# Will this change to a Trainium2 kernel pass its check?

The kernel runs 3 model parts in a row (whispe, codegen350, persimmon) on the 8 cores of one Trainium2 chip. It is written with Tile and Bass and kept as a source tree under src/, which a build step joins into one file. The check builds it, runs it in the instruction-level simulator with the race detector on, and compares the outputs with a reference. The source before the change passes.

## The change

~~~diff
--- a/src/common/banks.py
+++ b/src/common/banks.py
@@ -9,7 +9,7 @@
     "w.up": (2, 2), "w.down": (2, 4, 0, 2), "w.total": (0, 0), "w.down_trail": (2, 4),
     "c.turn": 2, "c.project": 3, "c.swap": 3, "c.values": 5,
     "c.up": (0, 2), "c.attend": {"s": (4, 5), "st": (4, 5), "av": 6, "row": 6},
-    "c.down": (4, 2, 0, 2), "c.total": (0, 6),
+    "c.down": (4, 2, 0, 2), "c.total": (0, 0),
     "p.turn": 4, "p.up": 0, "p.down": (4, 6, 0, 2), "p.total": (4, 6),
 }
 class Banks:
--- a/src/common/ffn.py
+++ b/src/common/ffn.py
@@ -16,17 +16,20 @@
         for first in range(0, self.hid.shape[1], group):
             ps = [k.banks.f32(f"{self.name}{i}", self.bank + first // per + i) for i in range(group // per)]
             at = [ps[i // per][:, 0, n * (i % per) : n * (i % per + 1)] for i in range(group)]
-            for kb in range(blocks):
-                if self.before and first == 0:
+            order = [(kb, i) for kb in range(blocks) for i in range(group)]
+            if first:
+                order = [(kb, i) for i in range(group) for kb in range(blocks)]
+            for kb, i in order:
+                if self.before and first == 0 and i == 0:
                     self.before(kb)
-                for i, m in enumerate(range(first, first + group)):
-                    k.nc.tensor.matmul(
-                        at[i], lhsT=self.w[:, kb, PARTS * m : PARTS * (m + 1)], rhs=h[:, :, kb, :],
-                        start=kb == 0 and i % per == 0, stop=kb == blocks - 1, skip_group_check=per > 1,
-                    )
-                    if kb == blocks - 1 and i % per == per - 1:
-                        self.ready += [(m - d, at[i - d]) for d in reversed(range(per))]
-                    yield
+                m = first + i
+                k.nc.tensor.matmul(
+                    at[i], lhsT=self.w[:, kb, PARTS * m : PARTS * (m + 1)], rhs=h[:, :, kb, :],
+                    start=kb == 0 and i % per == 0, stop=kb == blocks - 1, skip_group_check=per > 1,
+                )
+                if kb == blocks - 1 and i % per == per - 1:
+                    self.ready += [(m - d, at[i - d]) for d in reversed(range(per))]
+                yield
     def step(self, count):
         for _ in range(count):
             next(self.products, None)
--- a/src/persimmon/ffn_up.py
+++ b/src/persimmon/ffn_up.py
@@ -9,18 +9,21 @@
 def run(k):
     nc, z, split = k.nc, hidden(k, "e.h1", 32), "p (s j t) -> p s j t"
     relu, hid = k.take("p.relu"), [k.take(f"p.hid{i}") for i in range(2)]
-    for first in range(0, 8, 4):
-        ps = [k.banks.f32("p_up", PLAN["p.up"] + first // 2 + i) for i in range(2)]
-        at = [ps[i // 2][:, 0, 256 * (i % 2) : 256 * (i % 2 + 1)] for i in range(4)]
+    def product(ps, kb, m):
+        k.live["p.arrived"] = nc.tensor.matmul(
+            ps[:, 0, 256 * (m % 2) : 256 * (m % 2 + 1)], lhsT=block(k, 0, kb)[:, PARTS * m : PARTS * (m + 1)],
+            rhs=z[:, :, kb, :], start=kb == 0 and m % 2 == 0, stop=kb == 7, skip_group_check=True,
+        )
+    def square(ps, m):
+        pre, r = ps[:, 0, 256 * (m % 2) : 256 * (m % 2 + 1)], relu[:, m % 2, :].rearrange(split, s=8, t=SLICE)
+        nc.scalar.activation(out=r, in_=pre.rearrange(split, s=8, t=SLICE), func=ACT.Relu, bias=k["p.bias"][:, m : m + 1])
+        own = hid[m // 4][:, m % 4, :].rearrange("p (j s t) -> p s j t", s=8, t=SLICE)
+        nc.vector.tensor_tensor(out=own, in0=r, in1=r, op=ALU.mult)
+    for tiles in (range(4), range(4, 6), range(6, 8)):
+        ps = {m: k.banks.f32("p_up", PLAN["p.up"] + m // 2) for m in tiles[::2]}
         for kb in range(8):
-            for i in range(4):
-                m = first + i
-                k.live["p.arrived"] = nc.tensor.matmul(
-                    at[i], lhsT=block(k, 0, kb)[:, PARTS * m : PARTS * (m + 1)], rhs=z[:, :, kb, :],
-                    start=kb == 0 and i % 2 == 0, stop=kb == 7, skip_group_check=True,
-                )
-        for i in range(4):
-            m, r = first + i, relu[:, i % 2, :].rearrange(split, s=8, t=SLICE)
-            nc.scalar.activation(out=r, in_=at[i].rearrange(split, s=8, t=SLICE), func=ACT.Relu, bias=k["p.bias"][:, m : m + 1])
-            nc.vector.tensor_tensor(out=hid[m // 4][:, m % 4, :].rearrange("p (j s t) -> p s j t", s=8, t=SLICE), in0=r, in1=r, op=ALU.mult)
+            for m in tiles:
+                product(ps[m - m % 2], kb, m)
+        for m in tiles:
+            square(ps[m - m % 2], m)
 
--- a/src/schedule.py
+++ b/src/schedule.py
@@ -148,13 +148,13 @@
     p_fold.weights(k, (1,))
     add_constant()
     p_up.run(k)
+    w_hand.to_output(k, w.TRAIL, TRAIL, k["p.arrived"])
+    c_hand.to_output(k, c.LEAD, C_LEAD, k["p.arrived"])
+    p_down.run(k)
+    p_finish.run(k, 0)
     c_hand.total(k, c.TRAIL, C_TRAIL, PLAN["c.total"][1])
     c_hand.store(k, c.TRAIL)
     c_hand.to_rank0(k, c.TRAIL)
-    w_hand.to_output(k, w.TRAIL, TRAIL, k["p.arrived"])
-    c_hand.to_output(k, c.LEAD, C_LEAD, k["p.arrived"])
     c_hand.to_output(k, c.TRAIL, C_TRAIL)
-    p_down.run(k)
-    for half in range(2):
-        p_finish.run(k, half)
+    p_finish.run(k, 1)
 
~~~

## Review

The diff moves the calls of c_hand.total, store, to_rank0 and to_output for c.TRAIL in src/schedule.py behind p_down.run and p_finish.run(k, 0). This read is to show the order around the hunk and what c_hand, w_hand and p_finish are.

~~~text
$ cat -n src/schedule.py | sed -n '85,160p'
85	    lead.step(8)
86	    w_out.send(k, w.TRAIL, turn_trail, "e.h1", "w.hl1", shared=False)
87	    lead.run()
88	    k.stream.run_behind(p_plan.DOWN_LOADS[:2], k["w.arrived0"])
89	    w_out.keep(k, w.TRAIL)
90	    w_down.run(k, LEAD, PLAN["w.down"])
91	    for j in LEAD:
92	        w_down.send(k, j)
93	    trail.step(32)
94	    k.take("p.scaled")
95	    p_fold.weights(k, range(2, 6))
96	    trail.store()
97	    k.nc.scalar.preload_act_table_set(EXP_SET)
98	    k.take_rows("w.y", w.MINE)
99	    w_hand.total(k, w.LEAD, LEAD, PLAN["w.total"][0])
100	    c_norm.norm(k)
101	    w_down.run(k, TRAIL, PLAN["w.down_trail"])
102	    c_norm.send(k, PLAN["c.turn"])
103	def second_layer(k):
104	    fold = k.fold
105	    p_fold.weights(k, (6, 7, 0))
106	    w_hand.store(k, w.LEAD)
107	    c_attend.prepare(k)
108	    k.take_rows("c.y", c.MINE.stop)
109	    fold.step(8)
110	    add_constant = fold.turn()
111	    warm(k, PLAN["w.warm"], 12)
112	    c_qkv.project(k, PLAN["c.project"])
113	    k.stream.run_behind(p_plan.DOWN_LOADS[2:], k["c.arrived"])
114	    for j in TRAIL:
115	        w_down.send(k, j, k["c.arrived"])
116	    w_hand.to_rank0(k, w.LEAD)
117	    w_hand.to_output(k, w.LEAD, LEAD)
118	    lead, trail = (c_up.start(k, rows, bank) for rows, bank in zip((c.LEAD, c.TRAIL), PLAN["c.up"]))
119	    lead.step(4)
120	    c_qkv.turns(k, PLAN["c.swap"], lambda: lead.step(10))
121	    c_qkv.values(k, PLAN["c.values"])
122	    c_attend.maxima(k, 1, lambda: lead.step(4))
123	    c_attend.max_row(k, 1, nothing)
124	    c_attend.weights(k, 1, lambda: trail.step(3))
125	    c_attend.values(k, 1)
126	    trail.step(32)
127	    lead.store()
128	    trail.store()
129	    k.nc.scalar.preload_act_table_set(EXP_SET)
130	    c_attend.maxima(k, 0, nothing)
131	    c_down.run(k, 2)
132	    c_attend.max_row(k, 0, nothing)
133	    c_attend.weights(k, 0, nothing)
134	    c_down.run(k, 3)
135	    c_attend.values(k, 0)
136	    w_hand.total(k, w.TRAIL, TRAIL, PLAN["w.total"][1])
137	    w_hand.store(k, w.TRAIL)
138	    w_hand.to_rank0(k, w.TRAIL)
139	    c_hand.total(k, c.LEAD, C_LEAD, PLAN["c.total"][0])
140	    return add_constant
141	def third_layer(k, add_constant):
142	    p_norm.norm(k)
143	    c_down.run(k, 0)
144	    p_norm.send(k, PLAN["p.turn"])
145	    c_down.run(k, 1)
146	    c_hand.store(k, c.LEAD)
147	    c_hand.to_rank0(k, c.LEAD)
148	    p_fold.weights(k, (1,))
149	    add_constant()
150	    p_up.run(k)
151	    c_hand.total(k, c.TRAIL, C_TRAIL, PLAN["c.total"][1])
152	    c_hand.store(k, c.TRAIL)
153	    c_hand.to_rank0(k, c.TRAIL)
154	    w_hand.to_output(k, w.TRAIL, TRAIL, k["p.arrived"])
155	    c_hand.to_output(k, c.LEAD, C_LEAD, k["p.arrived"])
156	    c_hand.to_output(k, c.TRAIL, C_TRAIL)
157	    p_down.run(k)
158	    for half in range(2):
159	        p_finish.run(k, half)
~~~

Lines 150 to 159 show c_hand.total for TRAIL running before p_down.run in the old order; c_hand itself is not defined in those lines. This look at the top of src/schedule.py asks which modules c_hand, w_hand, p_finish and c_up name.

~~~text
$ cat -n src/schedule.py | sed -n '1,60p'
1	from src.codegen350 import attend as c_attend
2	from src.codegen350 import config as c
3	from src.codegen350 import down as c_down
4	from src.codegen350 import ffn_up as c_up
5	from src.codegen350 import hand_over as c_hand
6	from src.codegen350 import norm_in as c_norm
7	from src.codegen350 import plan as c_plan
8	from src.codegen350 import qkv as c_qkv
9	from src.codegen350 import rotary as c_rotary
10	from src.common import landing
11	from src.common.banks import PLAN
12	from src.common.norms import EXP_SET
13	from src.common.transpose import warm
14	from src.persimmon import down as p_down
15	from src.persimmon import ffn_up as p_up
16	from src.persimmon import finish as p_finish
17	from src.persimmon import fold as p_fold
18	from src.persimmon import norm_in as p_norm
19	from src.persimmon import plan as p_plan
20	from src.whispe import attend as w_attend
21	from src.whispe import config as w
22	from src.whispe import ffn_down as w_down
23	from src.whispe import ffn_up as w_up
24	from src.whispe import hand_over as w_hand
25	from src.whispe import norm_in as w_norm
26	from src.whispe import out_proj as w_out
27	from src.whispe import plan as w_plan
28	from src.whispe import qkv as w_qkv
29	STAGES = (
30	    "start", "w.norm", "w.qkv", "w.attend", "w.out", "w.up", "w.down", "w.hand", "c.norm", "w.late", "c.qkv", 
31	    "c.attend", "c.up", "c.down", "w.last", "c.hand", "p.norm", "c.late", "p.up", "p.down", "p.finish", "end",
32	)
33	LEAD, TRAIL = range(4), range(4, 6)
34	C_LEAD, C_TRAIL = range(2, 4), range(2)
35	def shards():
36	    return {**w_plan.SHARDS, **c_plan.SHARDS, **p_plan.SHARDS}
37	def buffers(tables):
38	    weights = [*w_plan.WEIGHTS, *c_plan.WEIGHTS, *p_plan.WEIGHTS]
39	    return [*tables, *landing.BUFFERS, *weights, *w_plan.WORK, *c_plan.WORK, *p_plan.WORK]
40	def load(k):
41	    group = []
42	    w_norm.load(k)
43	    for one in (w_qkv.load, w_out.load, w_hand.load, c_norm.load, c_hand.load, p_finish.load):
44	        one(k, group)
45	    k.nc.scalar.preload_act_table_set(EXP_SET)
46	    k.stream.run(w_plan.LOADS[:3])
47	    k.stream.small(k.nc.sync, group)
48	    k.stream.run(w_plan.LOADS[3:] + c_plan.LOADS)
49	    for one in (w_up.load, c_up.load, p_up.load):
50	        one(k)
51	    w_attend.prepare(k)
52	    k.take_rows("w.xl", w.MINE)
53	    k.consts.late()
54	def nothing():
55	    pass
56	def run(k):
57	    w_norm.run(k, w_qkv.Projections(k).step)
58	    k.stream.run(p_plan.UP_LOADS)
59	    k.local_rows(k["w.xl"], k.ins["whispe_x"], w.TILES)
60	    c_rotary.load(k)
~~~

Lines 5 and 16 name src/codegen350/hand_over.py and src/persimmon/finish.py as c_hand and p_finish. This read asks what the moved calls of c_hand read, write and allocate.

~~~text
$ cat -n src/codegen350/hand_over.py | sed -n '1,70p'
1	from src.common.finish import collect, copy_rows, reduce_rows
2	from src.common.finish import store as store_rows
3	from src.common.landing import partial
4	from src.common.params import row
5	def load(k, group):
6	    row(k, "c.bdn", k.ins["codegen350_b_down"], group)
7	def total(k, rows, tiles, bank):
8	    k.live[f"c.total{rows.start}"] = pair = k.banks.pair("c_sum", bank)
9	    reduce_rows(k, pair, [(j, partial(k, "e.got", 1024 * j, 1024)) for j in tiles], rows, "c.bdn", (k["w.y"],))
10	def store(k, rows):
11	    copy_rows(k, k["c.y"], k[f"c.total{rows.start}"], rows)
12	def to_rank0(k, rows):
13	    collect(k, k[f"e.c{rows.start}"], k["c.y"][rows, :])
14	def to_output(k, rows, tiles, after=None):
15	    store_rows(k, k[f"e.c{rows.start}"], k.outs[1], tiles.start, len(tiles), after)
~~~

The import line 16 of src/schedule.py names persimmon finish, whose half 0 now runs before c_hand.total of the trailing blocks. This read asks which tiles, banks and queues half 0 uses.

~~~text
$ cat -n src/persimmon/finish.py | sed -n '1,60p'
1	from src.common.banks import PLAN
2	from src.common.finish import collect, copy_rows, reduce_rows, store
3	from src.common.landing import partial
4	from src.common.params import row
5	from src.persimmon.config import FIRST, FIRST_COLUMN, ROWS, TILES
6	def load(k, group):
7	    row(k, "p.bdn", k.ins["persimmon_b_down"], group)
8	def run(k, half):
9	    y = k.live.get("p.y") or k.take("p.y")
10	    cols, pair = slice(1024 * half, 1024 * (half + 1)), k.banks.pair("p_sum", PLAN["p.total"][half])
11	    parts = [(FIRST + i, partial(k, "e.got", FIRST_COLUMN + 1024 * (TILES * half + i), 1024)) for i in range(TILES)]
12	    reduce_rows(k, pair, parts, ROWS, "p.bdn", (k["c.y"],), cols.start)
13	    copy_rows(k, y[:, cols], pair, ROWS)
14	    collect(k, k[f"e.p{half}"], y[ROWS, cols])
15	    store(k, k[f"e.p{half}"], k.outs[2][:, cols], 0, TILES, last=half == 1)
~~~

src/codegen350/hand_over.py line 11 fills k["c.y"] rows in store, and src/persimmon/finish.py line 12 passes k["c.y"] to reduce_rows for half 0. Does reduce_rows of src/common/finish.py read the rows of c.y that the moved c_hand.store(TRAIL) now writes later?

~~~text
$ cat -n src/common/finish.py | sed -n '1,60p'
1	from src.common.banks import WIDE
2	from src.common.order import behind
3	from src.common.params import add_row
4	from src.common.types import SLICE
5	ROW = 2048
6	def send_partial(k, got, part, after=None):
7	    k.exchange.scatter(got, part, "R (S t) c -> S (R t) c", after)
8	def reduce_rows(k, pair, parts, rows, bias, residuals, at=0):
9	    nc, sel, last = k.nc, k.consts.select, len(parts) - 1
10	    halves = [(slice(512 * n, 512 * (n + 1)), ps[rows, 0, :]) for n, ps in enumerate(pair)]
11	    for wide, out in halves:
12	        add_row(k, out, bias, slice(at + wide.start, at + wide.stop), start=True, stop=False)
13	        for one in residuals:
14	            nc.tensor.matmul(out, lhsT=k.consts.ident[:, rows], rhs=one[:, wide], start=False, stop=False)
15	    for i, (j, got) in enumerate(parts):
16	        for wide, out in halves:
17	            nc.tensor.matmul(out, lhsT=sel[:, j, rows], rhs=got[:, wide], start=False, stop=i == last)
18	def collect(k, box, rows):
19	    k.exchange.gather(box[:, :, :], rows, "R p c -> S R p c")
20	def copy_rows(k, out, pair, rows):
21	    k.nc.vector.tensor_copy(out=out[rows, :WIDE], in_=pair[0][rows, 0, :])
22	    k.nc.scalar.copy(out=out[rows, WIDE:], in_=pair[1][rows, 0, :])
23	def store(k, box, out, first, tiles, after=None, last=False):
24	    view = out.rearrange("(j r t) c -> j t r c", r=8, t=SLICE)
25	    for i in range(tiles):
26	        rows = box[:, i * SLICE : (i + 1) * SLICE, :].rearrange("r t c -> t r c")
27	        queue = (k.nc.sync, k.nc.scalar)[i % 2 if last else 0]
28	        dma = queue.dma_start(out=view[first + i], in_=rows, max_dma_last_dim=ROW)
29	        if after is not None:
30	            behind(k, dma, after, "keeps the queues free for an exchange")
~~~

src/common/finish.py line 14 reads all partitions of c.y through ident[:, ROWS], so half 0 takes the rows of c.y that ROWS names, now before the store of TRAIL. Which rows are ROWS, c.LEAD, c.TRAIL and MINE, who else uses c.y, e.got columns and their plan?

~~~text
$ grep -rnE '\bROWS\b *=|^(LEAD|TRAIL|MINE|FIRST|TILES|FIRST_COLUMN)\b.*=|MINE, |"c\.y"|def take_rows|"p\.y"|"e\.got"|"p\.hid|"p\.relu' src
src/schedule.py:33:LEAD, TRAIL = range(4), range(4, 6)
src/schedule.py:108:    k.take_rows("c.y", c.MINE.stop)
src/common/params.py:2:ROWS = {
src/common/landing.py:7:    Buffer("e.got", (128, 6144), BF16, "start", "end"),
src/common/kit.py:20:    def take_rows(self, name, used):
src/whispe/ffn_down.py:6:    send_partial(k, k["e.got"][:, 1024 * j : 1024 * (j + 1)], k[f"w.part{j}"][:], after)
src/whispe/config.py:2:TILES = TOKENS // 128
src/whispe/config.py:4:LEAD = slice(0, 64)
src/whispe/config.py:5:TRAIL = slice(64, 96)
src/whispe/config.py:6:MINE = 96
src/whispe/hand_over.py:9:    parts = [(j, partial(k, "e.got", 1024 * j, 1024)) for j in tiles]
src/persimmon/down.py:9:        pairs = [(k[f"p.hid{m // 4}"][:, m % 4, :], k[f"p.wdn{m // 2}"][:, m % 2, cols]) for m in range(8)]
src/persimmon/down.py:11:    k.pipeline.run("p_down", [k["p.hid0"], k["p.hid1"], *(k[f"p.wdn{i}"] for i in range(4))], jobs)
src/persimmon/down.py:14:        send_partial(k, k["e.got"][:, at : at + 1024], k[f"p.part{turn}"][:])
src/persimmon/ffn_up.py:11:    relu, hid = k.take("p.relu"), [k.take(f"p.hid{i}") for i in range(2)]
src/persimmon/config.py:2:TILES = TOKENS // 128
src/persimmon/config.py:3:FIRST = 2
src/persimmon/config.py:6:FIRST_COLUMN = 2048
src/persimmon/config.py:7:ROWS = slice(32, 64)
src/persimmon/plan.py:14:    Buffer("p.relu", (128, 2, 256), F32, "p.up", "p.up"),
src/persimmon/plan.py:15:    *(Buffer(f"p.hid{i}", (128, 4, 256), BF16, "p.up", "p.down") for i in range(2)),
src/persimmon/plan.py:17:    Buffer("p.y", (64, 2048), BF16, "p.down", "p.finish"),
src/persimmon/finish.py:9:    y = k.live.get("p.y") or k.take("p.y")
src/persimmon/finish.py:11:    parts = [(FIRST + i, partial(k, "e.got", FIRST_COLUMN + 1024 * (TILES * half + i), 1024)) for i in range(TILES)]
src/persimmon/finish.py:12:    reduce_rows(k, pair, parts, ROWS, "p.bdn", (k["c.y"],), cols.start)
src/codegen350/down.py:8:    send_partial(k, k["e.got"][:, 1024 * j : 1024 * (j + 1)], part[:])
src/codegen350/config.py:2:TILES = TOKENS // 128
src/codegen350/config.py:3:MINE = slice(0, 64)
src/codegen350/config.py:4:LEAD = slice(32, 64)
src/codegen350/config.py:5:TRAIL = slice(0, 32)
src/codegen350/norm_in.py:13:    turn_rows(k, "c_turn", bank, own, k["c.z"], MINE, lambda half: k.exchange.gather_blocks(to, own[:], half))
src/codegen350/hand_over.py:9:    reduce_rows(k, pair, [(j, partial(k, "e.got", 1024 * j, 1024)) for j in tiles], rows, "c.bdn", (k["w.y"],))
src/codegen350/hand_over.py:11:    copy_rows(k, k["c.y"], k[f"c.total{rows.start}"], rows)
src/codegen350/hand_over.py:13:    collect(k, k[f"e.c{rows.start}"], k["c.y"][rows, :])
src/codegen350/plan.py:33:    Buffer("c.y", (128, 1024), BF16, "w.late", "p.finish"),
~~~

The grep gives persimmon ROWS 32 to 64, equal to c LEAD, so rows 0 to 32 of c.y get values from c.TRAIL, and e.got columns 0 to 2048 feed C_TRAIL while persimmon begins at column 2048. Which rows does take_rows at src/common/kit.py line 20 clear for c.y with used 64?

~~~text
$ cat -n src/common/kit.py | sed -n '1,60p'
1	from dataclasses import dataclass, field
2	@dataclass
3	class Kit:
4	    tc: object
5	    nc: object
6	    ins: dict
7	    outs: list
8	    arena: object
9	    banks: object
10	    small: object
11	    stream: object = None
12	    exchange: object = None
13	    pipeline: object = None
14	    fold: object = None
15	    consts: object = None
16	    live: dict = field(default_factory=dict)
17	    def take(self, name):
18	        self.live[name] = self.arena.take(name)
19	        return self.live[name]
20	    def take_rows(self, name, used):
21	        tile = self.take(name)
22	        self.nc.vector.memset(tile[used:, :], 0.0)
23	        return tile
24	    def __getitem__(self, name):
25	        return self.live[name]
26	    def local_rows(self, tile, source, tiles):
27	        from concourse import bass
28	        pid = self.nc.sync.partition_id()
29	        view = source.rearrange("(j s t) n -> j s t n", s=8, t=16)
30	        for j in range(tiles):
31	            self.nc.sync.dma_start(out=tile[16 * j : 16 * (j + 1), :], in_=view[j, bass.ds(pid, 1), :, :].rearrange("o t n -> (o t) n"))
~~~

The diff puts the second c.total on pair bank 0 in place of 6 and lets p.total take banks 4 and then 6. What do Banks.pair and Banks.f32 of src/common/banks.py place, and do they wait for the former user of a bank?

~~~text
$ cat -n src/common/banks.py | sed -n '1,60p'
1	from src.common.types import BF16, F32, PARTS
2	BANK = 2048
3	WIDE = 512
4	PLAN = {
5	    "w.turn": (4, 5, 6, 7), "w.k": 0, "w.q": 2, "w.v": (6, 7),
6	    "w.attend": {"s": (0, 2), "st": (4, 5), "av": 6, "row": 7},
7	    "w.angle": 6, "w.warm": 5, "p.row": 6,
8	    "w.out": (2, 0), "w.turn2": (4, 2),
9	    "w.up": (2, 2), "w.down": (2, 4, 0, 2), "w.total": (0, 0), "w.down_trail": (2, 4),
10	    "c.turn": 2, "c.project": 3, "c.swap": 3, "c.values": 5,
11	    "c.up": (0, 2), "c.attend": {"s": (4, 5), "st": (4, 5), "av": 6, "row": 6},
12	    "c.down": (4, 2, 0, 2), "c.total": (0, 6),
13	    "p.turn": 4, "p.up": 0, "p.down": (4, 6, 0, 2), "p.total": (4, 6),
14	}
15	class Banks:
16	    def __init__(self, pool):
17	        self.pool = pool
18	    def f32(self, name, bank, count=1, parts=PARTS):
19	        assert 0 <= bank and bank + count <= 8
20	        return self.pool.tile([parts, count, WIDE], F32, offset=bank * BANK, name=name)
21	    def pair(self, name, bank):
22	        return [self.f32(f"{name}{n}", bank + n) for n in range(2)]
23	    def bf16(self, name, bank, shape):
24	        return self.pool.tile(list(shape), BF16, offset=bank * BANK, name=name)
~~~

src/codegen350/plan.py line 33 gives c.y a life from stage w.late to p.finish. Does that file's list of buffers around line 33 show what shares the memory of c.y, or a clear of it?

~~~text
$ cat -n src/codegen350/plan.py | sed -n '1,50p'
1	from src.common.arena import Buffer
2	from src.common.stream import Load, blocked, tall, whole
3	from src.common.types import AXES, BF16
4	SHARDS = {
5	    "codegen350_w_q": (None, AXES), "codegen350_w_k": (None, AXES), "codegen350_w_v": (None, AXES),
6	    "codegen350_w_o": (AXES, None), "codegen350_w_up": (None, AXES), "codegen350_b_up": (AXES,),
7	    "codegen350_w_down": (AXES, None),
8	}
9	WEIGHTS = [
10	    Buffer("c.wq", (128, 8, 128), BF16, "start", "c.qkv"),
11	    Buffer("c.wk", (128, 8, 128), BF16, "start", "c.qkv"),
12	    Buffer("c.wv", (128, 8, 128), BF16, "start", "c.qkv"),
13	    Buffer("c.wo", (128, 1024), BF16, "start", "c.late"),
14	    Buffer("c.wup", (128, 8, 512), BF16, "start", "c.late"),
15	    Buffer("c.wdn", (128, 4, 1024), BF16, "start", "c.late"),
16	    Buffer("c.cos", (128, 512), BF16, "start", "c.qkv"),
17	    Buffer("c.sin", (128, 512), BF16, "start", "c.qkv"),
18	]
19	WORK = [
20	    Buffer("c.angle", (128, 2, 4, 16), BF16, "start", "w.attend"),
21	    Buffer("c.wide", (128, 2, 4, 128), BF16, "w.attend", "w.attend"),
22	    Buffer("c.z", (64, 1024), BF16, "c.norm", "c.norm"),
23	    Buffer("c.hl", (128, 8, 64), BF16, "c.norm", "c.attend"),
24	    Buffer("c.raw", (128, 3, 512), BF16, "c.qkv", "c.qkv"),
25	    Buffer("c.turn", (128, 4, 512), BF16, "c.qkv", "c.qkv"),
26	    Buffer("c.q", (128, 2, 512), BF16, "w.late", "c.late"),
27	    Buffer("c.k", (128, 2, 512), BF16, "w.late", "c.late"),
28	    Buffer("c.v", (128, 2, 4, 128), BF16, "w.late", "c.late"),
29	    Buffer("c.p", (128, 2, 2, 4, 256), BF16, "c.attend", "c.late"),
30	    *(Buffer(f"c.mix{i}", (128, 256), BF16, "c.attend", "c.late") for i in range(2)),
31	    *(Buffer(f"c.hid{i}", (128, 4, 256), BF16, "c.attend", "c.late") for i in range(2)),
32	    *(Buffer(f"c.part{j}", (128, 1024), BF16, "c.down", "c.late") for j in range(4)),
33	    Buffer("c.y", (128, 1024), BF16, "w.late", "p.finish"),
34	]
35	LOADS = [
36	    Load("c.wq", whole, blocked("codegen350_w_q")),
37	    Load("c.wk", whole, blocked("codegen350_w_k")),
38	    Load("c.wv", whole, blocked("codegen350_w_v")),
39	    Load("c.wup", whole, blocked("codegen350_w_up")),
40	    Load("c.wo", whole, lambda ins: ins["codegen350_w_o"][:, :]),
41	    Load("c.wdn", whole, tall("codegen350_w_down")),
42	]
~~~

Kit.take_rows clears c.y rows 64 upward, Banks places tiles at fixed offsets and shows no wait, and plan.py shows a life but no neighbours of c.y. How does concourse treat memory that is allocated but unwritten, refusing it, filling it with NaN or naming a bad read?

~~~text
$ grep -rnE '[Uu]ninit|unwritten|[Nn]ever written|before.*written|stale' lib/concourse
(library or docs, not printed)
~~~

The diff moves collects around e.p0. What do the exchange and landing code in src/common show on gathers, slots, semaphores and partial, and how does the arena place tiles?

~~~text
$ grep -rnE 'def |Buffer\(|semaphore|sem|wait|offset|pool\.tile|class |memset' src/common
src/common/params.py:6:def columns(k, name, source, n, group=None):
src/common/params.py:8:def tall_columns(k, name, source, n):
src/common/params.py:10:def _load(k, name, view, shape, group=None):
src/common/params.py:18:def row(k, name, source, group):
src/common/params.py:22:def add_row(k, out, name, cols, **flags):
src/common/transpose.py:2:def turn(k, out, z, rows, block):
src/common/transpose.py:5:def turn_rows(k, name, bank, out, z, rows, send=None):
src/common/transpose.py:15:def warm(k, bank, count):
src/common/landing.py:4:    Buffer("e.mix", (128, 768), BF16, "start", "end"),
src/common/landing.py:5:    Buffer("e.h0", (128, 4096), BF16, "start", "end"),
src/common/landing.py:6:    Buffer("e.h1", (128, 2048), BF16, "start", "end"),
src/common/landing.py:7:    Buffer("e.got", (128, 6144), BF16, "start", "end"),
src/common/landing.py:14:def allocate(k):
src/common/landing.py:20:def mixed(k, lo, hi):
src/common/landing.py:22:def hidden(k, name, rows):
src/common/landing.py:24:def partial(k, name, at, width):
src/common/kit.py:3:class Kit:
src/common/kit.py:17:    def take(self, name):
src/common/kit.py:20:    def take_rows(self, name, used):
src/common/kit.py:22:        self.nc.vector.memset(tile[used:, :], 0.0)
src/common/kit.py:24:    def __getitem__(self, name):
src/common/kit.py:26:    def local_rows(self, tile, source, tiles):
src/common/arena.py:6:class Buffer:
src/common/arena.py:13:    def size(self):
src/common/arena.py:18:def pack(buffers, stages):
src/common/arena.py:35:class Arena:
src/common/arena.py:36:    def __init__(self, pool, buffers, stages):
src/common/arena.py:40:    def take(self, name):
src/common/arena.py:42:        return self.pool.tile(list(b.shape), b.dtype, offset=self.where[name], name=name.replace(".", "_"))
src/common/banks.py:15:class Banks:
src/common/banks.py:16:    def __init__(self, pool):
src/common/banks.py:18:    def f32(self, name, bank, count=1, parts=PARTS):
src/common/banks.py:20:        return self.pool.tile([parts, count, WIDE], F32, offset=bank * BANK, name=name)
src/common/banks.py:21:    def pair(self, name, bank):
src/common/banks.py:23:    def bf16(self, name, bank, shape):
src/common/banks.py:24:        return self.pool.tile(list(shape), BF16, offset=bank * BANK, name=name)
src/common/stream.py:5:class Load:
src/common/stream.py:9:class Stream:
src/common/stream.py:10:    def __init__(self, kit):
src/common/stream.py:12:        self.sems = [kit.tc.alloc_semaphore(f"stream{i}") for i in range(RING)]
(119 lines in all)
~~~

The printed part of the src/common listing names the landing buffers, the arena, the bank pool and the stream semaphores, but shows no bodies of the exchange code. For the moved total on bank 0: which banks and e.got columns does src/persimmon/down.py, named by the earlier grep, use?

~~~text
$ cat -n src/persimmon/down.py | sed -n '1,30p'
1	from src.common.banks import PLAN
2	from src.common.finish import send_partial
3	from src.persimmon.config import FIRST_COLUMN, TILES
4	TURNS = [(j, half) for half in range(2) for j in range(TILES)]
5	def run(k):
6	    jobs = []
7	    for turn, (j, half) in enumerate(TURNS):
8	        cols = slice(1024 * half, 1024 * (half + 1))
9	        pairs = [(k[f"p.hid{m // 4}"][:, m % 4, :], k[f"p.wdn{m // 2}"][:, m % 2, cols]) for m in range(8)]
10	        jobs.append((PLAN["p.down"][turn], pairs, j, k.take(f"p.part{turn}")))
11	    k.pipeline.run("p_down", [k["p.hid0"], k["p.hid1"], *(k[f"p.wdn{i}"] for i in range(4))], jobs)
12	    for turn in range(len(TURNS)):
13	        at = FIRST_COLUMN + 1024 * turn
14	        send_partial(k, k["e.got"][:, at : at + 1024], k[f"p.part{turn}"][:])
~~~

src/persimmon/down.py writes e.got from column 2048 on and uses pairs 4, 6, 0, 2, so the C_TRAIL columns 0 to 2048 are not overwritten by it. Left to find out: does the early read of c.y rows 0 to 32 decide the run?

## Verdict

1. The change puts p_finish.run(k, 0) before c_hand.total and c_hand.store of c.TRAIL, and moves that total to bank 0.
2. c.y is taken at src/schedule.py line 108; kit.py line 22 clears rows 64 upward. hand_over.py line 11 fills the slice it is given: c.LEAD is rows 32 to 64 (line 146 of schedule.py), c.TRAIL rows 0 to 32 (line 152). The grep for "c.y" over src shows no other writer.
3. persimmon/finish.py line 12 passes c.y as residual, and common/finish.py line 14 takes one[:, wide], all 128 partitions, as rhs. ident[:, 32:64] gives rows 0 to 32 no weight, but they are still read. Before, line 152 came ahead of both halves; now nothing writes these rows before half 0. This hazard fires: a wait cannot help where the write comes later in the program. Stale bytes there could be finite; the simulator likely reports the read.
4. e.got: C_TRAIL uses columns 0 to 2048, persimmon starts at 2048 (config.py line 6, down.py line 13). Closed against overlap.
5. Open: the wait when bank 0 changes hands (c_sum after p_down's third pair), the order of the gathers, and start and stop flags in the reordered products of common/ffn.py and p_up. They weigh less than step 3.

Forecast: bad read.

## The check

~~~text
tile_stack_whispe_codegen350_persimmon.py: 43 modules, 1362 lines
E   concourse.bass_interp.WorkerFailure: Worker process crashed during simulation: 1 (exit code 1), 2 (exit code 1), 3 (exit code 1), 4 (exit code 1), 5 (exit code 1), 6 (exit code 1), 7 (exit code 1), 8 (exit code 1)
E   Worker 1 raised RuntimeError: Attempt to read data for sbuf tensor c_y_1227 (id: 110) accessed memory that's potentially conflicting with
E     - w_p_223 (debug: Some(OpDebugInfo(OpDebugInfoData { op_name: None, tensorizer_id: None, filename: Some("tile_stack_whispe_codegen350_persimmon.py"), lineno: Some(45), bass_funcname: Some("common_arena__Arena.take"), kernel_name: Some("test_tile_stack_whispe_codegen350_persimmon:timed_kernel"), 
E    [len(self.mem_ids) = 144]
E   caused by RuntimeError: in instruction I-1885: OpDebugInfo(OpDebugInfoData { op_name: None, tensorizer_id: None, filename: Some("tile_stack_whispe_codegen350_persimmon.py"), lineno: Some(495), bass_funcname: Some("common_finish__reduce_rows"), kernel_name: Some("test_tile_stack_whispe_codegen350_persimmon:timed_kernel"), 
E   (The other workers' errors are in this exception's `raised`, and on stderr.)
1 failed
~~~

## Finding the cause

The output names c_y and w_p, with the read in reduce_rows, so c.y was read where bytes were last written through w.p. Does check.log give a second kind of error, or any other tensor, beside this one?

~~~text
$ grep -rnE 'Attempt to read|conflicting|raised|Race|Sem|deadlock|Deadlock' check.log
33:RuntimeError: Attempt to read data for sbuf tensor c_y_1227 (id: 110) accessed memory that's potentially conflicting with
53:RuntimeError: Attempt to read data for sbuf tensor c_y_1227 (id: 110) accessed memory that's potentially conflicting with
73:RuntimeError: Attempt to read data for sbuf tensor c_y_1227 (id: 110) accessed memory that's potentially conflicting with
93:RuntimeError: Attempt to read data for sbuf tensor c_y_1227 (id: 110) accessed memory that's potentially conflicting with
113:RuntimeError: Attempt to read data for sbuf tensor c_y_1227 (id: 110) accessed memory that's potentially conflicting with
133:RuntimeError: Attempt to read data for sbuf tensor c_y_1227 (id: 110) accessed memory that's potentially conflicting with
153:RuntimeError: Attempt to read data for sbuf tensor c_y_1227 (id: 110) accessed memory that's potentially conflicting with
173:RuntimeError: Attempt to read data for sbuf tensor c_y_1227 (id: 110) accessed memory that's potentially conflicting with
190:E   Worker 1 raised RuntimeError: Attempt to read data for sbuf tensor c_y_1227 (id: 110) accessed memory that's potentially conflicting with
194:E   (The other workers' errors are in this exception's `raised`, and on stderr.)
~~~

The message says c_y holds bytes of w_p, and src/codegen350/plan.py line 33 begins c.y at w.late. Where is w.p planned and used, and until which stage does it live, so that a clear of the whole of c.y at src/schedule.py line 108 comes after its readers?

~~~text
$ grep -rnE '"w\.p"|take_rows|MINE\.stop' src
src/schedule.py:52:    k.take_rows("w.xl", w.MINE)
src/schedule.py:98:    k.take_rows("w.y", w.MINE)
src/schedule.py:108:    k.take_rows("c.y", c.MINE.stop)
src/common/kit.py:20:    def take_rows(self, name, used):
src/whispe/plan.py:25:    Buffer("w.p", (128, 2, 2, 6, 256), BF16, "w.attend", "w.attend"),
src/whispe/out_proj.py:14:        k.take_rows(name, MINE)
src/whispe/attend.py:10:    k.take("w.p")
~~~

The take of c.y goes through Arena.take at src/common/arena.py line 40, which makes one pool tile at a fixed offset. What does Arena do with stages, and does a wider memset stay within the memory that the life of c.y reserves?

~~~text
$ cat -n src/common/arena.py | sed -n '1,45p'
1	from dataclasses import dataclass
2	from concourse import mybir
3	ALIGN = 64
4	LIMIT = 190 * 1024
5	@dataclass(frozen=True)
6	class Buffer:
7	    name: str
8	    shape: tuple
9	    dtype: object
10	    born: str
11	    dies: str
12	    @property
13	    def size(self):
14	        n = 4 if self.dtype == mybir.dt.float32 else 2
15	        for d in self.shape[1:]:
16	            n *= d
17	        return -(-n // ALIGN) * ALIGN
18	def pack(buffers, stages):
19	    at = {s: i for i, s in enumerate(stages)}
20	    placed, where = [], {}
21	    for b in buffers:
22	        lo, hi = at[b.born], at[b.dies]
23	        assert lo <= hi, f"{b.name} dies before it is born"
24	        busy = sorted((o, o + s) for o, s, l, h in placed if l <= hi and lo <= h)
25	        spot = 0
26	        for start, end in busy:
27	            if start - spot >= b.size:
28	                break
29	            spot = max(spot, end)
30	        assert spot + b.size <= LIMIT, f"{b.name}: no room at {spot} for {b.size} bytes"
31	        assert b.name not in where, f"{b.name} is listed twice"
32	        placed.append((spot, b.size, lo, hi))
33	        where[b.name] = spot
34	    return where
35	class Arena:
36	    def __init__(self, pool, buffers, stages):
37	        self.pool = pool
38	        self.buffers = {b.name: b for b in buffers}
39	        self.where = pack(buffers, stages)
40	    def take(self, name):
41	        b = self.buffers[name]
42	        return self.pool.tile(list(b.shape), b.dtype, offset=self.where[name], name=name.replace(".", "_"))
~~~

The check.log lines printed name c_y as the tensor read; w.p lives in stage w.attend, before c.y's w.late, and Arena reserves the full tile from its birth. Does clearing all rows of c.y at line 108 of src/schedule.py give the early read defined bytes?

The message names a read of c_y in reduce_rows that finds bytes last written through w_p, whose life ended in w.attend. Line 108 of src/schedule.py takes c.y and clears rows 64 upward. c_hand.store fills rows 32 to 64 for c.LEAD and rows 0 to 32 for c.TRAIL. src/common/finish.py line 14 feeds all 128 partitions of c.y to the matmul, though ident[:, rows] selects just 32 to 64. The change put p_finish.run(k, 0) ahead of c_hand.store(k, c.TRAIL), so rows 0 to 32 still hold the bytes of w.p. Clearing the whole tile when it is taken gives these rows finite zeros, and the moved order stays as it is.

~~~diff
--- a/src/schedule.py
+++ b/src/schedule.py
@@ -105,7 +105,7 @@
     p_fold.weights(k, (6, 7, 0))
     w_hand.store(k, w.LEAD)
     c_attend.prepare(k)
-    k.take_rows("c.y", c.MINE.stop)
+    k.take_rows("c.y", 0)
     fold.step(8)
     add_constant = fold.turn()
     warm(k, PLAN["w.warm"], 12)
~~~

The read error on c_y should go, since rows 0 to 32 are then zeros written through c.y and carry no weight in half 0. The run likely passes.

~~~text
tile_stack_whispe_codegen350_persimmon.py: 43 modules, 1362 lines
Relative error of output 0 in the simulator: 3.462e-03
Relative error of output 1 in the simulator: 4.902e-03
Relative error of output 2 in the simulator: 5.745e-03
1 passed
~~~

## Why

The change put p_finish.run(k, 0) ahead of c_hand.store(k, c.TRAIL) in src/schedule.py. That store fills rows 0 to 32 of c.y, while take_rows with c.MINE.stop, which is 64, cleared rows 64 upward. The matmul at src/common/finish.py line 14 reads all 128 partitions of c.y, although ident[:, rows] selects rows 32 to 64. The changed kernel failed on a read of c_y in reduce_rows, reported as potentially conflicting with w_p. With line 108 changed to clear the whole tile and the new order kept, the check passed, which bears out the uncleared rows as the cause. In these runs, a matmul over all partitions of c.y held where each row had been stored or cleared through c.y before it, and failed where rows that its ident columns do not select had been neither.

Read before the verdict: src/schedule.py:85-160, src/schedule.py:1-60, src/codegen350/hand_over.py:1-70, src/persimmon/finish.py:1-60, src/common/finish.py:1-60, src/common/kit.py:1-60, src/common/banks.py:1-60, src/codegen350/plan.py:1-50, src/persimmon/down.py:1-30.
